# Will this change to a Trainium2 kernel pass its check?

The kernel runs 3 model parts in a row (tinyllama, hgrn, minicpm2) on the 8 cores of one Trainium2 chip. It is written with Tile and Bass and kept as a source tree under src/, which a build step joins into one file. The check builds it, runs it in the instruction-level simulator with the race detector on, and compares the outputs with a reference. The source before the change passes.

## The change

~~~diff
--- a/src/common/consts.py
+++ b/src/common/consts.py
@@ -9,12 +9,13 @@
     ("warm", 1024, FIRST, LAST),
     ("turn", 256, FIRST, "attn"),
     ("mask", 256, FIRST, "attn"),
-    ("landing", 8192, "up2", LAST, 2),
+    ("landingy0A", 8192, "up2", "qkv3"), ("landingy0B", 8192, "up2", "qkv3"),
+    ("landingy1A", 8192, "tail", LAST), ("landingy1B", 8192, "tail", LAST), ("landingy2", 6144, "tail", LAST),
     ("vec_rows", 256, FIRST, "qkv"),
     ("vec", 34 * 4, FIRST, LAST),
     ("tiny", 64, FIRST, LAST, 48),
     ("sums", 768, "proj", "proj3", 3),
-    ("sums_all", 768, "proj", "tail", 4),
+    ("sums_all", 768, FIRST, "proj3", 4),
     ("pre", 1536, "upA", "proj3", 3),
     ("side", 384, "upA", "proj3", 3),
     ("lift", 384, "upA", "proj3", 2),
@@ -42,8 +43,4 @@
     t = cx.tile("mask", [128, 128], BF16)
     nc.gpsimd.memset(t[:], 0.0)
     nc.gpsimd.affine_select(out=t[:], in_=t[:], compare_op=ALU.is_ge, fill=MASKED, base=0, pattern=[[-1, 128]], channel_multiplier=1)
-def landings(cx):
-    cx.live["landings"] = [cx.tile("landing", [128, 4096], BF16) for _ in range(2)]
-    for t in cx["landings"]:
-        cx.nc.gpsimd.memset(t[:], 0.0)
 
--- a/src/common/exchange.py
+++ b/src/common/exchange.py
@@ -3,69 +3,67 @@
 from src.common.ctx import F32
 GROUPS = [list(range(8))]
 ARMS = 256
-RING = 48
-LOOSE = 2
+SLOTS = 64
 ROWS = "R p f -> S p R f"
-TO_RANK0 = "rank0"
 class Exchange:
-    def __init__(self, cx, order):
-        self.cx, self.order, self.at, self.unread = cx, order, -1, {}
+    def __init__(self, cx, groups):
+        self.cx, self.groups, self.at, self.todo, self.unread = cx, groups, -1, [], {}
         self._open_next()
     def _open_next(self):
         self.at += 1
-        if self.at == len(self.order):
+        if self.at == len(self.groups):
             return
-        cx, (name, stream, tiles) = self.cx, self.order[self.at]
-        self._settle(stream)
-        if stream == TO_RANK0:
-            cx["landings"].reverse()
-            landing = [cx["landings"][0][:]]
-        else:
-            landing = [cx.tile(buffer, shape, dtype, chunk)[:] for buffer, chunk, shape, dtype in tiles]
-        slots = RING if self.at == 0 else 4 if len(tiles) > 1 else 2
-        self.opening = cx.tc.collective(replica_groups=GROUPS, shared_outs=landing, sems=slots, stream=stream, alternate_barrier_sems=stream == TO_RANK0)
+        cx, group = self.cx, self.groups[self.at]
+        self.todo = [name for name, _ in group]
+        self._settle()
+        landing = [cx.tile(buffer, shape, dtype, chunk)[:] for _, tiles in group for buffer, chunk, shape, dtype in tiles]
+        slots = SLOTS if self.at == 0 else 2 * len(landing)
+        self.opening = cx.tc.collective(replica_groups=GROUPS, shared_outs=landing, sems=slots, stream=f"group{self.at % 2}")
         self.cc = self.opening.__enter__()
         self.free = list(self.cc.sems)
-    def _close(self):
-        self.opening.__exit__(None, None, None)
-        self._open_next()
-    def _settle(self, stream):
-        old = list(self.unread)[:-LOOSE] if len(self.unread) > LOOSE else []
-        for key in [*old, *(k for k in self.unread if k[0] == stream)]:
-            if key in self.unread:
-                cc, slot, count, sources = self.unread.pop(key)
-                cc.wait_inc(slot, count, acquire_for_writing=sources, block_collective=True)
+        for name in self.todo:
+            if "landing" + name in cx.live:
+                cx.nc.vector.memset(cx["landing" + name][:], 0.0)
+    def _sent(self, name):
+        assert self.todo.pop(0) == name, name
+        if not self.todo:
+            self.opening.__exit__(None, None, None)
+            self._open_next()
+    def _settle(self, loose=2):
+        for key in list(self.unread)[: max(len(self.unread) - loose, 0)]:
+            cc, slot, count, sources = self.unread.pop(key)
+            cc.wait_inc(slot, count, acquire_for_writing=sources, block_collective=True)
     def finish(self):
-        for key in list(self.unread):
-            self._settle(key[0])
+        self._settle(0)
     def send(self, name, parts, form="repeat", last=True):
-        assert self.order[self.at][0] == name, (self.order[self.at], name)
+        assert self.todo[0] == name, (self.todo, name)
+        self._settle(6)
         cc, arrived, read = self.cc, self.free.pop(), self.free.pop()
         total = 0
         for dst, src, pattern in parts:
             total += cc.remote_dma_broadcast_einops(dst, src, remote_sem=arrived, local_sem=read, **{form: pattern})
         cc.wait_inc(arrived, total, acquire=[dst for dst, _, _ in parts])
         count = len(parts) * self.cx.nc.gpsimd.remote_dma_broadcast_local_sem_inc
-        self.unread[self.order[self.at][1], name, last] = (cc, read, count, [src for _, src, _ in parts])
+        self.unread[name, last] = (cc, read, count, [src for _, src, _ in parts])
         if last:
-            self._close()
+            self._sent(name)
     def send_192(self, name, full, half, sent_full, sent_half):
         self.send(name, [(full, sent_full, ROWS), (half[0:64, 1:9], sent_half, ROWS), (half[64:128, 0:8], sent_half, ROWS)])
     def send_words(self, name, dst, src):
         self.send(name, [(dst[:].bitcast(F32), src[:].bitcast(F32), ROWS)])
     def send_to_rank0(self, name, shape, src):
-        assert self.order[self.at][0] == name, (self.order[self.at], name)
-        cx, cc = self.cx, self.cc
+        assert self.todo[0] == name, (self.todo, name)
+        cx, cc, arrived = self.cx, self.cc, self.free.pop()
         rows, width = shape
-        dst = cx["landings"][0][:rows, : 8 * width].rearrange("p (r f) -> p r f", r=8)
+        dst = cx["landing" + name][:rows, : 8 * width].rearrange("p (r f) -> p r f", r=8)
         for arm in cx.tc.SwitchCoreId([mybir.EngineType.Pool], n=ARMS):
             rank = arm.logical % 8
             peer = _route(arm, rank, 0)
-            cc.remote_dma(dst[:, rank], src, remote_sem=cc.sems[0], pid=peer.peer_pid, routing_id=peer.peer_routing_id, dma_engine_mask=peer.peer_dma_mask)
+            cc.remote_dma(dst[:, rank], src, remote_sem=arrived, pid=peer.peer_pid, routing_id=peer.peer_routing_id, dma_engine_mask=peer.peer_dma_mask)
             if rank == 0:
                 engines = sum(bin(_route(arm, r, 0).peer_dma_mask).count("1") for r in range(8))
-                cc.wait_inc(cc.sems[0], engines, acquire=[dst])
-        self._close()
+                cc.wait_inc(arrived, engines, acquire=[dst])
+        self._sent(name)
         return dst
 def _route(arm, sender, receiver):
     return get_cc_xor_peer_info(arm.logical - arm.logical % 8 + sender, sender ^ receiver, node_id_4=arm.node_id_4)
--- a/src/hgrn/plan.py
+++ b/src/hgrn/plan.py
@@ -8,9 +8,9 @@
     ("keep", 768, "gatesA", "gatesB", 4), ("leave", 768, "gatesA", "gatesB", 2), ("feed", 768, "gatesA", "gatesB", 4),
     ("lift2", 768, "gatesA", "gatesB", 2), ("side2", 384, "gatesA", "gatesB", 4), ("trail", 768, "gatesA", "gatesB", 4),
     ("z", 384, "gatesA", "tail", 4), ("z_full", 3072, "upB", "proj2B"), ("z_half", 3456, "upB", "proj2B"),
-    ("xn2", 1536, "downB", "proj3", 2), ("xg2", 768, "downB", "qkv3", 2), ("xg2_all", 6144, "gatesA", "proj3", 2),
+    ("xn2", 1536, "downB", "proj3", 2), ("xg2", 768, "downB", "qkv3", 2), ("xg2_allA", 6144, "gatesA", "proj3"), ("xg2_allB", 6144, "up2", "proj3"),
     ("row4", 768, "mid", "proj3", 2), ("hid2", 1536, "mid", "proj3", 3),
-    ("part2", 6144, "up2", "up3", 2), ("recv2", 6144, "gatesB", "proj3", 2),
+    ("part2", 6144, "up2", "up3", 2), ("recv2A", 6144, "up2", "proj3"), ("recv2T", 768, "tail", "proj3"), ("recv2D", 5376, "tail", "proj3"),
     ("y1", 1536, "up2", "fin3"), ("x3", 100, "tail", "mix"), ("x3_all", 832, "tail", "qkv3"),
 ]
 def rows_192(name):
@@ -32,13 +32,11 @@
 def _half(c):
     every = [128, 8, 2 * c.n]
     return {
-        "z": ("z" + c.name, c.name, [("z_full", c.name, [128, 8, c.n], BF16), ("z_half", c.name, [128, 9, c.n], BF16)]),
-        "xg2": ("xg2" + c.name, c.name, [("xg2_all", c.name, every, BF16), ("sums_all", "xg2" + c.name, [8, c.n], F32)]),
-        "y1": ("y1" + c.name, "rank0", []),
+        "z": [("z_full", c.name, [128, 8, c.n], BF16), ("z_half", c.name, [128, 9, c.n], BF16)],
+        "xg2": [("xg2_all", c.name, every, BF16), ("sums_all", "xg2" + c.name, [8, c.n], F32)],
+        "y1": [("landing", "y1" + c.name, [128, 4096], BF16)],
     }
-def _part(c, stream):
-    return ("part2" + c.name, stream, [("recv2", c.name, [128, 8, 2 * c.n], BF16)])
-EXCHANGES = {name + c.name: item for c in (A, B) for name, item in _half(c).items()}
-EXCHANGES |= {"part2A": _part(A, "A"), "part2T": _part(TAIL, "T"), "part2D": _part(BODY, "B")}
-EXCHANGES["x3"] = ("x3", "T", [("x3_all", "", [128, 8, 50], BF16)])
+EXCHANGES = {name + c.name: tiles for c in (A, B) for name, tiles in _half(c).items()}
+EXCHANGES |= {"part2" + c.name: [("recv2", c.name, [128, 8, 2 * c.n], BF16)] for c in (A, TAIL, BODY)}
+EXCHANGES["x3"] = [("x3_all", "", [128, 8, 50], BF16)]
 
--- a/src/minicpm2/plan.py
+++ b/src/minicpm2/plan.py
@@ -9,8 +9,8 @@
     ("qz", 1880, "up2", "scores"), ("own3", 48, "up2", "mix"), ("spread3", 48, "mix", "mix"),
     ("p3", 1284, "scores", "mix"), ("pT3", 720, "mix", "mix"), ("p_new", 144, "up2", "mix"),
     ("m4", 768, "mix", "mix"), ("mA", 48, "mix", "fin3"), ("mB", 48, "mix", "fin3"),
-    ("m_full", 384, "tail", "proj3"), ("m_half", 432, "tail", "proj3"),
-    ("xn3", 192, "proj3", "proj3"), ("sq3", 96, "proj3", "proj3"), ("x4", 100, "proj3", "fin3"), ("x4_all", 832, "qkv3", "fin3"),
+    ("m_full", 384, "tail", "proj3"), ("m_half", 448, "tail", "proj3"),
+    ("xn3", 192, "proj3", "proj3"), ("sq3", 96, "proj3", "proj3"), ("x4", 100, "proj3", "fin3"), ("x4_all", 832, "tail", "fin3"),
     ("h4", KT * 24 * 2, "up3", "up3"), ("side3", 960, "up3", "up3"), ("hid3", 960, "up3", "up3"), ("hidT3", 192, "up3", "up3"),
     ("part3", 768, "up3", "fin3"), ("y2", 768, "fin3", "fin3"),
 ]
@@ -30,12 +30,12 @@
     Load("wq3", "up2", "qkv3", by_ktiles(KT, 320, 12, lambda ins: [(at, ins["minicpm2_w_" + x]) for at, x in ((0, "q"), (192, "k"), (256, "v"))])),
     Load("v_past", "gatesB", "mix", _past("minicpm2_v_past")),
     Load("wp3", "upA", "proj3", rows_192("minicpm2_w_o_own")),
-    Load("wgu3", "qkv3", "up3", by_ktiles(KT, 960, 3, lambda ins: [(0, ins["minicpm2_w_gate"]), (480, ins["minicpm2_w_up"])])),
+    Load("wgu3", "scores", "up3", by_ktiles(KT, 960, 3, lambda ins: [(0, ins["minicpm2_w_gate"]), (480, ins["minicpm2_w_up"])])),
     Load("wd3", "mix", "up3", [([120, 4, 1536], _down)]),
 ]
 EXCHANGES = {
-    "m": ("m", "T", [("m_full", "", [128, 8, SEQS], BF16), ("m_half", "", [128, 9, SEQS], BF16)]),
-    "x4": ("x4", "T", [("x4_all", "", [128, 8, 50], BF16)]),
-    "y2": ("y2", "rank0", []),
+    "m": [("m_full", "", [128, 8, SEQS], BF16), ("m_half", "", [128, 9, SEQS], BF16)],
+    "x4": [("x4_all", "", [128, 8, 50], BF16)],
+    "y2": [("landing", "y2", [128, 8 * 384], BF16)],
 }
 
--- a/src/schedule.py
+++ b/src/schedule.py
@@ -11,9 +11,9 @@
 LOADS = p1.LOADS + p2.LOADS + p3.LOADS
 BUFFERS = consts.BUFFERS + p1.BUFFERS + p2.BUFFERS + p3.BUFFERS + [b for load in LOADS for b in load.buffers()]
 EXCHANGES = p1.EXCHANGES | p2.EXCHANGES | p3.EXCHANGES
-ORDER = (
-    "mixA", "mixB", "xg1A", "xg1B", "part1A", "y0gA", "zA", "xg2A", "part1B", "y0gB", "zB", "part2A", "xg2B",
-    "y0A", "part2T", "y0B", "x3", "m", "part2D", "y1A", "x4", "y1B", "y2",
+GROUPS = (
+    ("mixA", "mixB", "xg1A", "xg1B"), ("part1A",), ("y0gA",), ("zA",), ("xg2A", "part1B"), ("y0gB",), ("zB",),
+    ("part2A", "xg2B", "y0A", "y0B"), ("part2T", "x3", "m", "part2D", "y1A", "x4", "y1B", "y2"),
 )
 ORDERED = {getattr(mybir.EngineType, e) for e in ("PE", "Activation", "DVE", "Pool", "SP")}
 ANY = tuple(range(7))
@@ -37,18 +37,18 @@
     inputs.load(cx)
     inputs.load_small(cx)
     vectors.load(cx)
-    cx.stream.feed("wo1", "wgu1")
-    cx.exchange = Exchange(cx, [EXCHANGES[name] for name in ORDER])
+    cx.stream.feed("wo1", "wgu1", "wd1")
+    cx.exchange = Exchange(cx, [[(name, EXCHANGES[name]) for name in group] for group in GROUPS])
 def tinyllama(cx):
     qkv1.run(cx)
     consts.build(cx)
+    attention.run(cx, {1: lambda: attention.send(cx, A), 2: lambda: attention.send(cx, B)})
     vectors.turn(cx)
     gates.prepare(cx)
-    attention.run(cx, {1: lambda: attention.send(cx, A), 2: lambda: attention.send(cx, B)})
     go(project1.run(cx, A, 0), project1.run(cx, B, 1))
     up, scale = mlp1.up_by_rows(cx, A), mlp1.row(cx, A)
     cx.stream.hold(some(up, 1))
-    cx.stream.feed("wd1", "wg2", "wp2", "k_past", "wd2", "wp3")
+    cx.stream.feed("wg2", "wp2", "k_past", "wd2", "wp3")
     some(up, 6)
     some(scale, 1)
     some(up, 3)
@@ -92,7 +92,6 @@
     cx.stream.hold(some(gated, 1))
     cx.stream.feed("v_past")
     go(gated, scan.run(cx, B))
-    consts.landings(cx)
     qkv3.prepare(cx)
     go(up, mlp2.down(cx, A, ANY))
     projected = project2.run(cx, B, 6)
@@ -103,7 +102,7 @@
     go(projected, turning)
     tail, scale = mlp2.up(cx, TAIL, B, ANY, early=True), mlp2.row(cx, B)
     some(tail, 1)
-    go(scale, finish1.store(cx, A, 6), tail, mlp2.down(cx, TAIL, ANY), finish1.store(cx, B, 5))
+    go(scale, finish1.store(cx, A, 6), finish1.store(cx, B, 5), tail, mlp2.down(cx, TAIL, ANY))
 def minicpm2(cx):
     body = (unit for stage in (mlp2.up(cx, BODY, B, (0, 1, 2)), mlp2.down(cx, BODY, (0, 1, 2))) for unit in stage)
     go(finish2.reduce(cx, A, A, 6))
@@ -111,10 +110,10 @@
     go(finish2.reduce(cx, TAIL, B, 6))
     some(body, 1)
     asking = qkv3.run(cx)
-    cx.stream.hold(some(asking, 1))
-    cx.stream.feed("wgu3")
+    some(asking, 1)
     some(body, 1)
     go(asking)
+    cx.stream.feed("wgu3")
     scored = scores.run(cx)
     some(scored, 1)
     some(body, 1)
--- a/src/tinyllama/attention.py
+++ b/src/tinyllama/attention.py
@@ -1,55 +1,54 @@
-from src.common import matmul, softmax, transpose
+from src.common import softmax, transpose
 from src.common.ctx import BF16, F32
 from src.common.exchange import ROWS
 from src.tinyllama import qkv
 from src.tinyllama.config import HEADS, TT
-LAG_NORM, LAG_FLIP, LAG_MIX = 1, 2, 4
+LAG_FLIP, LAG_MIX = 1, 2
 def run(cx, after):
-    items = [(t, head) for t in range(TT) for head in range(HEADS)]
-    cx.live["mix_banks"] = [None] * (HEADS // 2)
+    items = [(t, pair) for t in range(TT) for pair in range(HEADS // 2)]
+    cx.live["mix_banks"] = [cx.bank([128, 384], F32, (4 + pair,)) for pair in range(HEADS // 2)]
     p, pT = {}, {}
+    qkv.tile(cx, 0)
     for n in range(len(items) + LAG_MIX):
         if n < len(items):
-            t, head = items[n]
-            if n == 0:
-                qkv.tile(cx, 0)
-            p[n] = _weights(cx, t, head)
-            matmul.keep_warm(cx, 512 if t < 2 else 256, 7)
-            if head == 1 and t + 1 < TT:
+            t, pair = items[n]
+            p[n] = _weights(cx, t, pair)
+            if pair == 0 and t + 1 < TT:
                 qkv.tile(cx, t + 1)
-        if 0 <= n - LAG_NORM < len(items):
-            weights, total = p[n - LAG_NORM]
-            softmax.normalise(cx, weights, total)
         if 0 <= n - LAG_FLIP < len(items):
-            pT[n - LAG_FLIP] = _flip(cx, p.pop(n - LAG_FLIP)[0], *items[n - LAG_FLIP])
+            pT[n - LAG_FLIP] = [_flip(cx, weights, total, items[n - LAG_FLIP][0]) for weights, total in p.pop(n - LAG_FLIP)]
         if 0 <= n - LAG_MIX:
-            t, head = items[n - LAG_MIX]
-            _mix(cx, pT.pop(n - LAG_MIX), t, head)
-            if head == HEADS - 1 and t in after:
+            t, pair = items[n - LAG_MIX]
+            _mix(cx, pT.pop(n - LAG_MIX), t, pair)
+            if pair == HEADS // 2 - 1 and t in after:
                 after[t]()
-def _weights(cx, t, head):
-    nc, at, keys = cx.nc, (head % 2) * 64, (t + 1) * 128
-    ps = cx.bank([128, keys], F32, (0, 1, 6))
-    q, k = cx["qT"][at : at + 64, head // 2, t * 128 : keys], cx["kT"][at : at + 64, :keys]
-    nc.tensor.matmul(ps[:], lhsT=q, rhs=k, start=True, stop=False)
-    nc.tensor.matmul(ps[:, t * 128 :], lhsT=cx["ident"][:], rhs=cx["mask"][:], start=False, stop=True)
-    p = cx.tile("p", [128, keys], BF16)
-    return p[:], softmax.exponents(cx, ps[:], p[:])
-def _flip(cx, p, t, head):
+def _weights(cx, t, pair):
+    nc, keys, out = cx.nc, (t + 1) * 128, []
+    banks = [cx.bank([128, keys], F32, (0, 1, 6)) for _ in range(2)]
+    for side, ps in enumerate(banks):
+        at = side * 64
+        q, k = cx["qT"][at : at + 64, pair, t * 128 : keys], cx["kT"][at : at + 64, :keys]
+        nc.tensor.matmul(ps[:], lhsT=q, rhs=k, start=True, stop=False)
+    for ps in banks:
+        nc.tensor.matmul(ps[:, t * 128 :], lhsT=cx["ident"][:], rhs=cx["mask"][:], start=False, stop=True)
+    for ps in banks:
+        p = cx.tile("p", [128, keys], BF16)
+        out.append((p[:], softmax.exponents(cx, ps[:], p[:])))
+    return out
+def _flip(cx, p, total, t):
     nc = cx.nc
+    softmax.normalise(cx, p, total)
     ps = cx.bank([128, t + 1, 128], BF16, (2, 3))
     for j in range(t + 1):
         transpose.to_bank(cx, ps[:, j, :], [(0, p[:, j * 128 : j * 128 + 128])])
     pT = cx.tile("pT", [128, t + 1, 128], BF16)
     nc.scalar.copy(pT[:], ps[:])
     return pT
-def _mix(cx, pT, t, head):
-    if t == 0 and head % 2 == 0:
-        cx["mix_banks"][head // 2] = cx.bank([128, 384], F32, (4 + head // 2,))
-    at = (head % 2) * 64
-    out = cx["mix_banks"][head // 2][at : at + 64, t * 128 : t * 128 + 128]
-    for j in range(t + 1):
-        cx.nc.tensor.matmul(out, lhsT=cx["v"][:, j, :], rhs=pT[:, j, :], start=j == 0, stop=j == t)
+def _mix(cx, both, t, pair):
+    for side, pT in enumerate(both):
+        out = cx["mix_banks"][pair][side * 64 : side * 64 + 64, t * 128 : t * 128 + 128]
+        for j in range(t + 1):
+            cx.nc.tensor.matmul(out, lhsT=cx["v"][:, j, :], rhs=pT[:, j, :], start=j == 0, stop=j == t)
 def send(cx, chunk):
     nc = cx.nc
     mixT = cx.tile("mixT", [128, 2, chunk.n], BF16)
--- a/src/tinyllama/plan.py
+++ b/src/tinyllama/plan.py
@@ -10,9 +10,9 @@
     ("qT", 1536, "qkv", "attn"), ("kT", 768, "qkv", "attn"), ("v", 384, "qkv", "attn"),
     ("p", 768, "attn", "attn", 5), ("pT", 768, "attn", "attn", 6),
     ("mixT", 768, "attn", "upA", 2), ("mix_all", 6144, "in", "proj", 2),
-    ("xn1", 1536, "proj", "mid", 2), ("xg1", 768, "proj", "upB", 2), ("xg1_allA", 6144, "attn", "upA"), ("xg1_allB", 6144, "attn", "upB"),
+    ("xn1", 1536, "proj", "mid", 2), ("xg1", 768, "proj", "upB", 2), ("xg1_allA", 6144, "in", "upA"), ("xg1_allB", 6144, "in", "upB"),
     ("row2", 768, "upA", "upB", 2), ("hid1A", 2304, "upA", "upB"), ("hid1B", 2304, "upA", "downB"),
-    ("part1", 6144, "upA", "gatesB"), ("recv1", 6144, "proj", "mid"),
+    ("part1", 6144, "upA", "gatesB"), ("recv1A", 6144, "proj", "upB"), ("recv1B", 6144, "gatesA", "mid"),
     ("y0", 768, "upB", "tail", 2), ("y0g", 768, "upB", "up2", 2), ("y0g_all", 6144, "upA", "gatesB"),
 ]
 def _p_major(name, chunk):
@@ -33,7 +33,7 @@
     Load("wq", "in", "qkv", [([128, 4, 256], _p_major("tinyllama_w_q", 4)(k)) for k in range(0, KT, 4)]),
     Load("wo1", "in", "proj", by_ktiles(KT, 256, 8, lambda ins: [(0, ins["tinyllama_w_o"])])),
     Load("wgu1", "in", "upB", by_ktiles(KT, 2 * HIDDEN + 64, 2, lambda ins: [(0, ins["tinyllama_w_gate"]), (HIDDEN + 64, ins["tinyllama_w_up"])])),
-    Load("wd1", "upA", "downB", _down + [([128, 1, 2048], _down_last, _pad)]),
+    Load("wd1", "in", "downB", _down + [([128, 1, 2048], _down_last, _pad)]),
 ]
 def join_ends(cx, piece):
     t = cx.stream.arrived["wgu1"][piece]
@@ -41,11 +41,11 @@
 def _half(c):
     every = [128, 8, 2 * c.n]
     return {
-        "mix": ("mix" + c.name, c.name, [("mix_all", c.name, every, BF16)]),
-        "xg1": ("xg1" + c.name, c.name, [("xg1_all", c.name, every, BF16), ("sums_all", "xg1" + c.name, [8, c.n], F32)]),
-        "part1": ("part1" + c.name, c.name, [("recv1", c.name, every, BF16)]),
-        "y0g": ("y0g" + c.name, c.name, [("y0g_all", c.name, every, BF16), ("sums_all", "y0g" + c.name, [8, c.n], F32)]),
-        "y0": ("y0" + c.name, "rank0", []),
+        "mix": [("mix_all", c.name, every, BF16)],
+        "xg1": [("xg1_all", c.name, every, BF16), ("sums_all", "xg1" + c.name, [8, c.n], F32)],
+        "part1": [("recv1", c.name, every, BF16)],
+        "y0g": [("y0g_all", c.name, every, BF16), ("sums_all", "y0g" + c.name, [8, c.n], F32)],
+        "y0": [("landing", "y0" + c.name, [128, 4096], BF16)],
     }
-EXCHANGES = {name + c.name: item for c in (A, B) for name, item in _half(c).items()}
+EXCHANGES = {name + c.name: tiles for c in (A, B) for name, tiles in _half(c).items()}
 
--- a/src/tinyllama/qkv.py
+++ b/src/tinyllama/qkv.py
@@ -1,4 +1,4 @@
-from src.common import matmul, norm, transpose
+from src.common import norm, transpose
 from src.common.ctx import ALU, BF16, F32
 from src.tinyllama import inputs
 from src.tinyllama.config import D, KT, TT
@@ -13,12 +13,12 @@
     for k in range(KT):
         if k == 4:
             inputs.spread(cx)
+        if k == 11:
+            _tables(cx)
         for ps, w in zip(banks, weights):
             nc.tensor.matmul(ps[:], lhsT=w(k), rhs=cx["h1"][:, k, :], start=k == 0, stop=k == KT - 1)
-    matmul.keep_warm(cx, 4096, 0)
     kv, q0, q1 = banks
     raw_kv, raw_q = cx.tile("raw_kv", [128, 384], BF16), cx.tile("raw_q", [128, 2, 384], BF16)
-    _tables(cx)
     nc.scalar.mul(raw_kv[0:64], kv[0:64], 0.125)
     nc.vector.tensor_copy(raw_q[:, 0, :], q0[:])
     nc.scalar.copy(raw_q[:, 1, :], q1[:])
~~~

## Review

The diff rewrites many BUFFERS rows, each with a first and last stage, and moves vectors.turn and gates.prepare behind attention.run. Where are BUFFERS, FIRST and LAST turned into addresses and checked, and where do stage names get used?

~~~text
$ grep -rnE 'BUFFERS|FIRST|LAST\b|PHASES|STAGES|\.stage|def tile|def bank|landing|keep_warm|_settle' src
src/main.py:7:def tile_stack_tinyllama_hgrn_minicpm2_kernel(tc, ins, outs):
src/minicpm2/plan.py:5:BUFFERS = [
src/schedule.py:12:BUFFERS = consts.BUFFERS + p1.BUFFERS + p2.BUFFERS + p3.BUFFERS + [b for load in LOADS for b in load.buffers()]
src/schedule.py:21:    places = arena.solve(BUFFERS)
src/schedule.py:95:    consts.landings(cx)
src/schedule.py:126:    matmul.keep_warm(cx, 8192, 3)
src/schedule.py:128:    matmul.keep_warm(cx, 6144, 3)
src/common/ctx.py:11:    def tile(self, name, shape, dtype, chunk=""):
src/common/ctx.py:25:    def bank(self, shape, dtype, ring):
src/common/consts.py:2:from src.common.timeline import FIRST, LAST
src/common/consts.py:4:BUFFERS = [
src/common/consts.py:5:    ("ident", 256, FIRST, LAST),
src/common/consts.py:6:    ("ident32", 512, FIRST, LAST),
src/common/consts.py:7:    ("ones32", 512, FIRST, LAST),
src/common/consts.py:8:    ("ones", 2, FIRST, LAST),
src/common/consts.py:9:    ("warm", 1024, FIRST, LAST),
src/common/consts.py:10:    ("turn", 256, FIRST, "attn"),
src/common/consts.py:11:    ("mask", 256, FIRST, "attn"),
src/common/consts.py:12:    ("landing", 8192, "up2", LAST, 2),
src/common/consts.py:13:    ("vec_rows", 256, FIRST, "qkv"),
src/common/consts.py:14:    ("vec", 34 * 4, FIRST, LAST),
src/common/consts.py:15:    ("tiny", 64, FIRST, LAST, 48),
src/common/consts.py:22:    ("y_own", 1024, "up2", LAST, 2),
src/common/consts.py:45:def landings(cx):
src/common/consts.py:46:    cx.live["landings"] = [cx.tile("landing", [128, 4096], BF16) for _ in range(2)]
src/common/consts.py:47:    for t in cx["landings"]:
src/common/matmul.py:9:def keep_warm(cx, columns, bank):
src/common/exchange.py:19:        self._settle(stream)
src/common/exchange.py:21:            cx["landings"].reverse()
src/common/exchange.py:22:            landing = [cx["landings"][0][:]]
src/common/exchange.py:24:            landing = [cx.tile(buffer, shape, dtype, chunk)[:] for buffer, chunk, shape, dtype in tiles]
src/common/exchange.py:26:        self.opening = cx.tc.collective(replica_groups=GROUPS, shared_outs=landing, sems=slots, stream=stream, alternate_barrier_sems=stream == TO_RANK0)
src/common/exchange.py:32:    def _settle(self, stream):
src/common/exchange.py:40:            self._settle(key[0])
src/common/exchange.py:60:        dst = cx["landings"][0][:rows, : 8 * width].rearrange("p (r f) -> p r f", r=8)
src/common/timeline.py:16:FIRST, LAST = NAMES[0], NAMES[-1]
src/tinyllama/plan.py:5:BUFFERS = [
src/tinyllama/attention.py:17:            matmul.keep_warm(cx, 512 if t < 2 else 256, 7)
src/tinyllama/qkv.py:18:    matmul.keep_warm(cx, 4096, 0)
src/tinyllama/qkv.py:33:def tile(cx, t):
(41 lines in all)
~~~

Grep showed arena.solve(BUFFERS) at src/schedule.py:21 and tile at src/common/ctx.py:11. How does src/schedule.py set up places, pools and scheduling, and in which order do the stages run around the hunks?

~~~text
$ cat -n src/schedule.py | sed -n '1,80p'
1	from concourse import bass, mybir
2	from src.common import arena, consts, matmul, vectors
3	from src.common.chunks import A, B, BODY, TAIL
4	from src.common.ctx import BF16, F32, Ctx
5	from src.common.exchange import Exchange
6	from src.common.stream import Stream
7	from src.common.weave import run as go, some
8	from src.tinyllama import plan as p1, inputs, qkv as qkv1, attention, project as project1, mlp as mlp1, finish as finish1
9	from src.hgrn import plan as p2, gates, scan, project as project2, mlp as mlp2, finish as finish2
10	from src.minicpm2 import plan as p3, cache, qkv as qkv3, scores, mix, project as project3, mlp as mlp3, finish as finish3
11	LOADS = p1.LOADS + p2.LOADS + p3.LOADS
12	BUFFERS = consts.BUFFERS + p1.BUFFERS + p2.BUFFERS + p3.BUFFERS + [b for load in LOADS for b in load.buffers()]
13	EXCHANGES = p1.EXCHANGES | p2.EXCHANGES | p3.EXCHANGES
14	ORDER = (
15	    "mixA", "mixB", "xg1A", "xg1B", "part1A", "y0gA", "zA", "xg2A", "part1B", "y0gB", "zB", "part2A", "xg2B",
16	    "y0A", "part2T", "y0B", "x3", "m", "part2D", "y1A", "x4", "y1B", "y2",
17	)
18	ORDERED = {getattr(mybir.EngineType, e) for e in ("PE", "Activation", "DVE", "Pool", "SP")}
19	ANY = tuple(range(7))
20	def run(tc, ins, outs):
21	    places = arena.solve(BUFFERS)
22	    with tc.tile_pool(name="arena", bufs=1) as sbuf, tc.psum_pool(name="banks", bufs=1) as psum:
23	        cx = Ctx(tc, dict(ins), outs, sbuf, psum, places)
24	        owned = bass.ds((cx.pid % 6) * 256, 256)
25	        for name in ("hgrn_w_o", "minicpm2_w_o"):
26	            cx.ins[name + "_own"] = cx.ins[name][:, owned]
27	        cx.stream = Stream(cx, LOADS)
28	        with tc.manual_schedule(engines=ORDERED):
29	            start(cx)
30	            hgrn(cx, tinyllama(cx))
31	            minicpm2(cx)
32	            cx.exchange.finish()
33	def start(cx):
34	    consts.warm(cx)
35	    consts.identity(cx, "ident", BF16)
36	    consts.identity(cx, "ident32", F32)
37	    inputs.load(cx)
38	    inputs.load_small(cx)
39	    vectors.load(cx)
40	    cx.stream.feed("wo1", "wgu1")
41	    cx.exchange = Exchange(cx, [EXCHANGES[name] for name in ORDER])
42	def tinyllama(cx):
43	    qkv1.run(cx)
44	    consts.build(cx)
45	    vectors.turn(cx)
46	    gates.prepare(cx)
47	    attention.run(cx, {1: lambda: attention.send(cx, A), 2: lambda: attention.send(cx, B)})
48	    go(project1.run(cx, A, 0), project1.run(cx, B, 1))
49	    up, scale = mlp1.up_by_rows(cx, A), mlp1.row(cx, A)
50	    cx.stream.hold(some(up, 1))
51	    cx.stream.feed("wd1", "wg2", "wp2", "k_past", "wd2", "wp3")
52	    some(up, 6)
53	    some(scale, 1)
54	    some(up, 3)
55	    go(scale)
56	    some(up, 4)
57	    scale, down = mlp1.row(cx, B), mlp1.down(cx, A, ANY)
58	    some(scale, 1)
59	    go(up)
60	    up = mlp1.up(cx, B, early=True)
61	    some(up, 1)
62	    go(scale)
63	    some(up, 1)
64	    go(down)
65	    return up
66	def hgrn(cx, up):
67	    summed = finish1.reduce(cx, A, 6)
68	    some(up, 2)
69	    some(summed, 1)
70	    some(up, 1)
71	    go(summed)
72	    go(up)
73	    cx.stream.feed("wgu2", count=3)
74	    p2.join_ends(cx)
75	    go(gates.run(cx, A, (0, 1, 2, 3, 4)), scan.run(cx, A))
76	    down, projected = mlp1.down(cx, B, ANY), project2.run(cx, A, 6)
77	    some(down, 6)
78	    cx.stream.hold(some(projected, 1))
79	    cx.stream.feed("wgu2")
80	    some(down, 1)
~~~

The file src/schedule.py runs vectors.turn and gates.prepare before attention.run inside a manual schedule; the diff puts both after it, while consts.py printed vec_rows as ending in stage "qkv". Which tiles and banks does vectors.turn read and write?

~~~text
$ cat -n src/common/vectors.py | sed -n '1,60p'
1	from concourse import bass
2	from src.common.ctx import BF16, F32
3	ROWS = {
4	    "tinyllama_g_m": 0, "hgrn_g_a": 2, "hgrn_g_m": 4, "hgrn_b_u": 6, "hgrn_b_f": 8, "minicpm2_g_a": 10, "minicpm2_g_m": 22,
5	}
6	COUNT = 34
7	OWNED = ("hgrn_g_a", "hgrn_g_m")
8	def load(cx):
9	    nc = cx.nc
10	    t = cx.tile("vec_rows", [COUNT, 128], BF16)
11	    nc.vector.memset(t[:], 0.0)
12	    for name, row in ROWS.items():
13	        v = cx.ins[name]
14	        v = v[bass.ds((cx.pid % 6) * 256, 256)] if name in OWNED else v[:]
15	        queue = nc.sync if name in OWNED else nc.scalar
16	        full = v.shape[0] // 128
17	        queue.dma_start(out=t[row : row + full, :], in_=v[: full * 128].rearrange("(r c) -> r c", c=128))
18	        if v.shape[0] % 128:
19	            queue.dma_start(out=t[row + full : row + full + 1, : v.shape[0] % 128], in_=v[full * 128 :].rearrange("(r c) -> r c", r=1))
20	    b = cx.tile("bias_o", [1, 256], BF16)
21	    nc.sync.dma_start(out=b[:], in_=cx.ins["hgrn_b_o"][bass.ds((cx.pid % 6) * 256, 256)].unsqueeze(0))
22	def turn(cx):
23	    nc, t = cx.nc, cx["vec_rows"]
24	    ps = cx.bank([128, COUNT], BF16, (7,))
25	    nc.tensor.transpose(ps[:], t[:], cx["ident"][:COUNT, :COUNT])
26	    nc.vector.tensor_copy(cx.tile("vec", [128, COUNT], F32)[:], ps[:])
27	def columns(cx, name, count):
28	    return cx["vec"][:, ROWS[name] : ROWS[name] + count]
29	def column(cx, name, n=0):
30	    at = ROWS[name] + n
31	    return cx["vec"][:, at : at + 1]
~~~

The file src/schedule.py places each BUFFERS row with arena.solve and FIRST and LAST come from timeline.py by the first grep. How does arena.solve decide which two rows may share bytes, and does it know about the order of calls?

~~~text
$ cat -n src/common/arena.py | sed -n '1,60p'
1	import random
2	from src.common.timeline import STAGE
3	LIMIT = 207 * 1024
4	ALIGN = 32
5	TRIES = 2000
6	def solve(buffers):
7	    rows = []
8	    for name, size, first, last, *slots in buffers:
9	        step, slots = -(-size // ALIGN) * ALIGN, slots[0] if slots else 1
10	        rows.append((step * slots, name, STAGE[first], STAGE[last], step, slots))
11	    assert len({r[1] for r in rows}) == len(rows), "two buffers share a name"
12	    tops = []
13	    for seed in range(TRIES):
14	        shuffle = random.Random(seed)
15	        weight = {r[1]: r[0] * (r[3] - r[2] + 2) * shuffle.uniform(0.4, 1.0) for r in rows}
16	        places, top = _place(sorted(rows, key=lambda r: (-weight[r[1]], r[1])))
17	        if top <= LIMIT:
18	            return places
19	        tops.append(top)
20	    raise AssertionError(f"no room: {min(tops)}; needed by stage {_needed(rows)}")
21	def _place(rows):
22	    placed, places = [], {}
23	    for total, name, first, last, step, slots in rows:
24	        at = 0
25	        for low, high in sorted((o, o + t) for o, t, f, l in placed if f <= last and first <= l):
26	            if at + total <= low:
27	                break
28	            at = max(at, high)
29	        placed.append((at, total, first, last))
30	        places[name] = (at, step, slots)
31	    return places, max(o + t for o, t, _, _ in placed)
32	def _needed(rows):
33	    return {stage: sum(r[0] for r in rows if r[2] <= n <= r[3]) for stage, n in STAGE.items()}
~~~

By line 25 of arena.py rows may share bytes if their stage ranges do not overlap, so vec_rows ending at "qkv" frees its bytes for rows that begin later, while vectors.py:23-25 reads it in turn. What does cx.tile do with an old tile at the same bytes, and what does cx.bank do?

~~~text
$ cat -n src/common/ctx.py | sed -n '1,60p'
1	from concourse import mybir
2	BF16, F32, I32 = mybir.dt.bfloat16, mybir.dt.float32, mybir.dt.int32
3	ALU, ACT = mybir.AluOpType, mybir.ActivationFunctionType
4	BANK = 2048
5	class Ctx:
6	    def __init__(self, tc, ins, outs, sbuf, psum, places):
7	        self.tc, self.nc, self.ins, self.outs = tc, tc.nc, ins, outs
8	        self.sbuf, self.psum, self.places = sbuf, psum, places
9	        self.live, self.turns = {}, {}
10	        self.pid = self.nc.sync.partition_id()
11	    def tile(self, name, shape, dtype, chunk=""):
12	        place = name + chunk if name + chunk in self.places else name
13	        offset, step, slots = self.places[place]
14	        turn = self.turns.get(place, 0)
15	        self.turns[place] = turn + 1
16	        size = 2 if dtype == BF16 else 4
17	        for n in shape[1:]:
18	            size *= n
19	        assert size <= step, f"{name}: {size} bytes in a buffer of {step}"
20	        t = self.sbuf.tile(list(shape), dtype, offset=offset + (turn % slots) * step, name=f"{name}{turn}")
21	        self.live[name + chunk] = t
22	        return t
23	    def __getitem__(self, name):
24	        return self.live[name]
25	    def bank(self, shape, dtype, ring):
26	        turn = self.turns.get(ring, 0)
27	        self.turns[ring] = turn + 1
28	        return self.psum.tile(list(shape), dtype, offset=ring[turn % len(ring)] * BANK, name=f"bank{ring[turn % len(ring)]}")
~~~

The file arena.py takes its stage numbers from STAGE in src/common/timeline.py, which the first grep also showed as the home of FIRST and LAST. In what order do "in", "qkv", "attn", "proj" and the later stages stand there?

~~~text
$ cat -n src/common/timeline.py | sed -n '1,30p'
1	NAMES = (
2	    "in", "qkv", "attn", "proj",
3	    "upA",
4	    "upB",
5	    "gatesA",
6	    "downB",
7	    "mid",
8	    "gatesB",
9	    "up2",
10	    "proj2B",
11	    "tail",
12	    "qkv3", "scores", "mix", "proj3",
13	    "up3", "fin3",
14	)
15	STAGE = {name: n for n, name in enumerate(NAMES)}
16	FIRST, LAST = NAMES[0], NAMES[-1]
~~~

In timeline.py 2, "qkv" stands before "attn", so rows beginning at "attn" may lie on vec_rows (ctx.py 20 passes the offset), and turn now reads it after them. Other hazards: landing memset after __enter__, and stream group{at%2} reopened with unsettled waits. Where does the library define overlap release, collective streams, block_collective and its acquisition?

~~~text
$ grep -rnE 'block_collective|alternate_barrier_sems|def collective|overlapp?(s|ing)|(was|already|been) released|use.after.release|shared_outs|released_tile|wait_for_release|def wait_inc' lib/concourse
(library or docs, not printed)
~~~

That grep in lib pointed to bass.py 1303 and 1458 and open_sends.py 656, but did not show what release or collective reopening does. Do the docs state what a tile at the same offset does to an older tile that is read later, and what an unsettled wait means for a stream?

~~~text
$ grep -rnE 'block_collective|same (address|offset|bytes|place)|reads? (of|from) (a|the) (released|old)|released|stream=|same stream|offset=' docs
(library or docs, not printed)
~~~

That docs grep pointed to docs/trainium-docs/programming-models/02-tile.md 48 to 62 for tiles with offsets; it showed nothing on collective streams, which stays open. What exactly happens to a read of vec_rows that comes after a first write to a later tile on its bytes, a stall or a read of foreign data?

~~~text
$ cat -n docs/trainium-docs/programming-models/02-tile.md | sed -n '46,66p'
(library or docs, not printed)
~~~

Line 48 of that docs page answered: a later tile's first write waits for the last use of the older tile on its bytes, so turn reading vec_rows behind attention can close a cycle if an attention tile lies there. Which rows live in "in", "qkv" or "attn", and who reads vec, turn or vec_rows?

~~~text
$ grep -rnE '"(in|qkv|attn)",|"(qkv|attn)"[,)]|FIRST,|"(turn|vec|vec_rows|mask)"\]|vectors\.|def _small|def by_ktiles' src
src/minicpm2/qkv.py:18:    at = vectors.ROWS[gain]
src/minicpm2/qkv.py:19:    g = cx["vec"][:, at : at + KT].rearrange("p (c m) -> p c m", m=2).unsqueeze(3).to_broadcast([128, OWNERS, 2, SEQS])
src/schedule.py:39:    vectors.load(cx)
src/schedule.py:45:    vectors.turn(cx)
src/common/stream.py:50:def by_ktiles(count, columns, chunk, parts):
src/common/consts.py:2:from src.common.timeline import FIRST, LAST
src/common/consts.py:5:    ("ident", 256, FIRST, LAST),
src/common/consts.py:6:    ("ident32", 512, FIRST, LAST),
src/common/consts.py:7:    ("ones32", 512, FIRST, LAST),
src/common/consts.py:8:    ("ones", 2, FIRST, LAST),
src/common/consts.py:9:    ("warm", 1024, FIRST, LAST),
src/common/consts.py:10:    ("turn", 256, FIRST, "attn"),
src/common/consts.py:11:    ("mask", 256, FIRST, "attn"),
src/common/consts.py:13:    ("vec_rows", 256, FIRST, "qkv"),
src/common/consts.py:14:    ("vec", 34 * 4, FIRST, LAST),
src/common/consts.py:15:    ("tiny", 64, FIRST, LAST, 48),
src/common/vectors.py:23:    nc, t = cx.nc, cx["vec_rows"]
src/common/vectors.py:28:    return cx["vec"][:, ROWS[name] : ROWS[name] + count]
src/common/vectors.py:31:    return cx["vec"][:, at : at + 1]
src/common/timeline.py:2:    "in", "qkv", "attn", "proj",
src/common/timeline.py:16:FIRST, LAST = NAMES[0], NAMES[-1]
src/common/residual.py:13:    g = vectors.columns(cx, gain, 2).unsqueeze(2).to_broadcast([128, 2, n])
src/tinyllama/plan.py:6:    ("x", 4096, "in", "qkv", 3), ("x_own", 1536, "in", "proj"), ("junk", 4096, "in", "qkv"), ("h1", 12288, "in", "qkv"),
src/tinyllama/plan.py:7:    ("sums1", 12, "in", "qkv"), ("gain1", 32, "in", "qkv"), ("wkv", 4096, "in", "qkv"),
src/tinyllama/plan.py:8:    ("angles", 768, "in", "qkv", 2), ("turned", 1536, "qkv", "attn", 2), ("row1", 1536, "qkv", "qkv"),
src/tinyllama/plan.py:9:    ("raw_kv", 768, "qkv", "attn"), ("raw_q", 1536, "qkv", "attn"), ("rot", 1024, "attn", "attn", 6),
src/tinyllama/plan.py:10:    ("qT", 1536, "qkv", "attn"), ("kT", 768, "qkv", "attn"), ("v", 384, "qkv", "attn"),
src/tinyllama/plan.py:11:    ("p", 768, "attn", "attn", 5), ("pT", 768, "attn", "attn", 6),
src/tinyllama/plan.py:12:    ("mixT", 768, "attn", "upA", 2), ("mix_all", 6144, "in", "proj", 2),
src/tinyllama/plan.py:13:    ("xn1", 1536, "proj", "mid", 2), ("xg1", 768, "proj", "upB", 2), ("xg1_allA", 6144, "attn", "upA"), ("xg1_allB", 6144, "attn", "upB"),
src/tinyllama/plan.py:32:    Load("wkv_raw", "in", "qkv", [([128, 2, KT, 64], _kv_piece)]),
src/tinyllama/plan.py:33:    Load("wq", "in", "qkv", [([128, 4, 256], _p_major("tinyllama_w_q", 4)(k)) for k in range(0, KT, 4)]),
src/tinyllama/plan.py:34:    Load("wo1", "in", "proj", by_ktiles(KT, 256, 8, lambda ins: [(0, ins["tinyllama_w_o"])])),
src/tinyllama/plan.py:35:    Load("wgu1", "in", "upB", by_ktiles(KT, 2 * HIDDEN + 64, 2, lambda ins: [(0, ins["tinyllama_w_gate"]), (HIDDEN + 64, ins["tinyllama_w_up"])])),
src/tinyllama/attention.py:35:    nc.tensor.matmul(ps[:, t * 128 :], lhsT=cx["ident"][:], rhs=cx["mask"][:], start=False, stop=True)
src/tinyllama/qkv.py:46:    nc.tensor.matmul(swapped[:n], lhsT=cx["turn"][:n, :n], rhs=raw, start=True, stop=True)
src/hgrn/gates.py:7:    cx.nc.vector.tensor_scalar(out=half[:], in0=vectors.columns(cx, "hgrn_b_f", 2), scalar1=1.5, scalar2=0.5, op0=ALU.add, op1=ALU.mult)
src/hgrn/gates.py:40:    nc.vector.scalar_tensor_tensor(out=feed[:], in0=lift[:], scalar=vectors.column(cx, "hgrn_b_u", n)[:rows], in1=leave[:], op0=ALU.add, op1=ALU.mult)
src/hgrn/plan.py:6:    ("half_bias", 8, "in", "gatesB"), ("bias_o", 512, "in", "proj2B"), ("ones_row", 384, "in", "proj2B"),
~~~

The grep listed rows beginning at "attn" and absent in "in" and "qkv", among them rot, p, pT and mixT in tinyllama/plan.py 9 to 12; arena.py 25 lets them lie on vec_rows. Which engines in tinyllama/qkv.py write rot, and does a PE instruction ahead of turn need it?

~~~text
$ cat -n src/tinyllama/qkv.py | sed -n '7,62p'
7	    nc = cx.nc
8	    inputs.join_kv(cx)
9	    for t in range(TT):
10	        inputs.turn(cx, t)
11	    banks = [cx.bank([128, 384], F32, (b,)) for b in BANKS]
12	    weights = [lambda k: cx["wkv"][:, k, :], *(lambda k, m=m: cx.stream.ktile("wq", k)[:, m * 128 : m * 128 + 128] for m in range(2))]
13	    for k in range(KT):
14	        if k == 4:
15	            inputs.spread(cx)
16	        for ps, w in zip(banks, weights):
17	            nc.tensor.matmul(ps[:], lhsT=w(k), rhs=cx["h1"][:, k, :], start=k == 0, stop=k == KT - 1)
18	    matmul.keep_warm(cx, 4096, 0)
19	    kv, q0, q1 = banks
20	    raw_kv, raw_q = cx.tile("raw_kv", [128, 384], BF16), cx.tile("raw_q", [128, 2, 384], BF16)
21	    _tables(cx)
22	    nc.scalar.mul(raw_kv[0:64], kv[0:64], 0.125)
23	    nc.vector.tensor_copy(raw_q[:, 0, :], q0[:])
24	    nc.scalar.copy(raw_q[:, 1, :], q1[:])
25	    nc.vector.tensor_copy(raw_kv[64:128], kv[64:128])
26	    cx.tile("qT", [128, 2, 384], BF16), cx.tile("kT", [128, 384], BF16), cx.tile("v", [128, TT, 64], BF16)
27	def _tables(cx):
28	    scale = cx.live["scale1"] = norm.scale_columns(cx, cx["sums1"][:], D)
29	    row = norm.row_broadcast(cx, scale, "row1", (7,))
30	    cx.live["tables"] = [cx.tile("turned", [128, 384], F32) for _ in range(2)]
31	    for ps, out in zip(cx["angle_banks"], cx["tables"]):
32	        cx.nc.vector.tensor_tensor(out=out[:], in0=ps[:], in1=row[:], op=ALU.mult)
33	def tile(cx, t):
34	    nc, tokens = cx.nc, slice(t * 128, t * 128 + 128)
35	    kv, q, qT, kT = cx["raw_kv"], cx["raw_q"], cx["qT"], cx["kT"]
36	    _rotate(cx, kv[0:64, tokens].unsqueeze(1), tokens, kT[0:64, tokens].unsqueeze(1))
37	    nc.scalar.copy(kT[64:128, tokens], kT[0:64, tokens])
38	    _rotate(cx, q[:, :, tokens], tokens, qT[:, :, tokens])
39	    ps = cx.bank([128, 64], BF16, (7,))
40	    transpose.to_bank(cx, ps, [(0, kv[64:128, tokens])])
41	    nc.vector.tensor_scalar(out=cx["v"][:, t, :], in0=ps[:], scalar1=cx["scale1"][:, t : t + 1], scalar2=None, op0=ALU.mult)
42	def _rotate(cx, raw, tokens, out):
43	    nc, (n, m, width) = cx.nc, raw.shape
44	    cos, sin = (x[:n, tokens].unsqueeze(1).to_broadcast([n, m, width]) for x in cx["tables"])
45	    swapped = cx.bank([128, m, width], F32, (7,))
46	    nc.tensor.matmul(swapped[:n], lhsT=cx["turn"][:n, :n], rhs=raw, start=True, stop=True)
47	    straight, crossed = cx.tile("rot", [128, m, width], F32), cx.tile("rot", [128, m, width], F32)
48	    nc.gpsimd.tensor_tensor(out=straight[:n], in0=raw, in1=cos, op=ALU.mult)
49	    nc.vector.tensor_tensor(out=crossed[:n], in0=swapped[:n], in1=sin, op=ALU.mult)
50	    nc.vector.tensor_tensor(out=out, in0=straight[:n], in1=crossed[:n], op=ALU.add)
~~~

The earlier grep in lib pointed to open_sends.py 656 for block_collective, and the diff keeps up to two read waits unsettled while the stream group{at%2} is opened again. What does open_sends.py demand of a send whose wait comes later than the next collective?

~~~text
$ cat -n lib/concourse/open_sends.py | sed -n '610,670p'
(library or docs, not printed)
~~~

The lines of open_sends.py show that an unsettled read wait matters where the descriptor rings are reset, but not how a stream reopens, so that hazard stays open. The lines of tinyllama/qkv.py show that rot is written on GpSimd and Vector and feeds kT and qT. Does the check stop on the vec_rows cycle?

## Verdict

1. The diff moves vectors.turn behind attention.run. Its PE transpose (vectors.py:25) is the last use of vec_rows, whose row still ends at "qkv" (consts.py:13).
2. Before, turn ran ahead of attention (schedule.py:45-47), so an attention tile that waited for it would not have closed this cycle. The stage range in the arena agreed with the order.
3. arena.py:25 separates rows with overlapping stages. "attn" follows "qkv" (timeline.py:2), so rot, p, pT and mixT, which begin at "attn" (tinyllama/plan.py:9-12), may lie on vec_rows. Tile makes a later tile's first write wait for the older tile's last use (02-tile.md:48).
4. If rot shares the bytes, its write (qkv.py:48-49) waits for turn, while kT and qT (qkv.py:36-38, 50) and the score matmuls, ahead of turn on PE under manual_schedule (schedule.py:28), wait for rot. With pT, the scalar copy waits for turn and the mix matmul for pT. Both are cycles.
5. The exact offsets come from a random search and were not computed. Overlap is likely: vec_rows is small and placed late, in the lowest gap of "in" to "qkv", while attention rows fill bytes that end with "qkv".
6. Open: landing memsets behind __enter__, streams reopened with two reads unsettled, the new stage ranges. No line read closes them; they weigh less.
7. Likely outcome: the build reports a deadlock.

Forecast: deadlock.

## The check

~~~text
tile_stack_tinyllama_hgrn_minicpm2.py: 41 modules, 1369 lines
E   concourse.bass_interp.DeadlockException: Deadlock detected!
E   Tile wg2.00_887 (needed by I-5043, InstRemoteWaitInc from src/common/stream.py:35) is waiting for a slot of tag 'offset=22528 bytes=5120 bufs=1 align_bytes=32' of pool 'arena' (bufs=1); live tiles on the bytes of that tag's free slots: mix_all1_249.
E   Tile pT5_631 (needed by I-632, InstTensorCopy from src/tinyllama/attention.py:45) is waiting for a slot of tag 'offset=55872 bytes=512 bufs=1 align_bytes=32' of pool 'arena' (bufs=1); live tiles on the bytes of that tag's free slots: vec_rows0_156.
E   Tile bank3_662 (needed by I-663, InstMatmult from src/common/transpose.py:6) is waiting for a slot of tag 'offset=6144 bytes=2048 bufs=1 align_bytes=32' of pool 'banks' (bufs=1); all of that tag's slots are held by bank3_628.
E   If the tiles on a line above must be live at the same time, raise bufs= for their tag or give some of them another tag.
E   If tiles on the same bytes must be live at the same time, give one of them other bytes, for example with offset= or a larger ring window.
Core 0 deadlocked waiting for tile slot wg2.00_887 (space=SB, bytes=655360, tag=Some("offset=22528 bytes=5120 bufs=1 align_bytes=32_arena_95")) in I-5043
Core 0 deadlocked waiting for tile slot pT5_631 (space=SB, bytes=65536, tag=Some("offset=55872 bytes=512 bufs=1 align_bytes=32_arena_95")) in I-632
Core 0 deadlocked waiting for tile slot bank3_662 (space=PSUM, bytes=262144, tag=Some("offset=6144 bytes=2048 bufs=1 align_bytes=32_banks_98")) in I-663
(cores stuck: [0]; every core's waits and its program are in check.log)
1 failed
~~~

## Finding the cause

In the output pT5_631 at attention.py:45 waits for vec_rows0_156. It also names wg2 behind mix_all1 and bank3. Which lines in src/ use vec_rows, hold the stages of wg2 and mix_all, and read mix_all?

~~~text
$ grep -rnE 'vec_rows|"wg2"|mix_all|vectors\.turn|attention\.run' src
src/schedule.py:45:    attention.run(cx, {1: lambda: attention.send(cx, A), 2: lambda: attention.send(cx, B)})
src/schedule.py:46:    vectors.turn(cx)
src/schedule.py:51:    cx.stream.feed("wg2", "wp2", "k_past", "wd2", "wp3")
src/common/consts.py:14:    ("vec_rows", 256, FIRST, "qkv"),
src/common/vectors.py:10:    t = cx.tile("vec_rows", [COUNT, 128], BF16)
src/common/vectors.py:23:    nc, t = cx.nc, cx["vec_rows"]
src/tinyllama/project.py:5:    nc, mix, own, n = cx.nc, cx["mix_all" + chunk.name], cx["x_own"], chunk.n
src/tinyllama/plan.py:12:    ("mixT", 768, "attn", "upA", 2), ("mix_all", 6144, "in", "proj", 2),
src/tinyllama/plan.py:44:        "mix": [("mix_all", c.name, every, BF16)],
src/tinyllama/attention.py:57:    cx.exchange.send("mix" + chunk.name, [(cx["mix_all" + chunk.name][:], mixT[:].rearrange("p m t -> p (m t)"), ROWS)])
src/hgrn/gates.py:15:        last = matmul.accumulate(cx, [(ps[name][:], lambda k: cx.stream.ktile("wg2", k)[:, at : at + 128])], ktiles)
src/hgrn/plan.py:24:    Load("wg2", "upA", "gatesB", by_ktiles(KT, 640, 4, lambda ins: [(0, ins["hgrn_w_f"]), (256, ins["hgrn_w_u"]), (448, ins["hgrn_w_y"])])),
src/hgrn/plan.py:30:    for t in cx.stream.arrived["wg2"]:
~~~

The grep shows vectors.py:23 as the reader of vec_rows, turn behind attention.run at schedule.py:45-46, and wg2 starting at "upA" after mix_all ends at "proj", so the wg2 wait likely follows from the stalled attention. Does the build complete when vec_rows keeps its bytes through "attn"?

The message names pT5_631, needed by the copy at src/tinyllama/attention.py:45, at offset 55872 on the bytes of the live vec_rows0_156. The change moved vectors.turn behind attention.run (src/schedule.py:45-46), but src/common/consts.py:14 still ends vec_rows at "qkv", so src/common/arena.py:25 lets pT, which begins at "attn", share the bytes. The copy waits for the last use of vec_rows, the PE transpose at src/common/vectors.py:25. That transpose stands behind the mix matmuls of attention on PE, and those need pT5, so each waits for the other. The bank3 wait is a flip behind this copy, and wg2 waits for mix_all1, which project1 reads only later; both likely follow from the first cycle.

~~~diff
--- a/src/common/consts.py
+++ b/src/common/consts.py
@@ -11,7 +11,7 @@
     ("mask", 256, FIRST, "attn"),
     ("landingy0A", 8192, "up2", "qkv3"), ("landingy0B", 8192, "up2", "qkv3"),
     ("landingy1A", 8192, "tail", LAST), ("landingy1B", 8192, "tail", LAST), ("landingy2", 6144, "tail", LAST),
-    ("vec_rows", 256, FIRST, "qkv"),
+    ("vec_rows", 256, FIRST, "attn"),
     ("vec", 34 * 4, FIRST, LAST),
     ("tiny", 64, FIRST, LAST, 48),
     ("sums", 768, "proj", "proj3", 3),
~~~

With vec_rows live through "attn", the arena keeps rot, p, pT and mixT off its bytes, so the pT5 wait disappears and the build likely completes. The check likely passes; the landing memsets and the reopened streams remain the places where another failure could appear.

~~~text
tile_stack_tinyllama_hgrn_minicpm2.py: 41 modules, 1369 lines
Relative error of output 0 in the simulator: 4.647e-03
Relative error of output 1 in the simulator: 6.338e-03
Relative error of output 2 in the simulator: 6.594e-03
1 passed
~~~

## Why

The change moved vectors.turn behind attention.run, but consts.py still ended vec_rows at "qkv", so arena.py could give its bytes to pT, which begins at "attn". The failed build names pT5_631, needed by the copy at attention.py:45, waiting at offset 55872 with vec_rows0_156 live on those bytes. The last use of vec_rows is turn's PE transpose, placed under manual_schedule behind the mix matmuls that need pT: a cycle. Ending vec_rows at "attn" was the single edit, and the check passed. That edit enters the whole placement, so the runs do not isolate this overlap from other moved offsets, nor separate the wg2 and bank3 waits. In these runs, the build deadlocked where turn came behind attention with the vec_rows row ending at "qkv", and held where turn preceded attention or the row reached "attn".

Read before the verdict: src/schedule.py:1-80, src/common/vectors.py:1-60, src/common/arena.py:1-60, src/common/ctx.py:1-60, src/common/timeline.py:1-30, docs/trainium-docs/programming-models/02-tile.md:46-66, src/tinyllama/qkv.py:7-62, lib/concourse/open_sends.py:610-670.
